# Will this change to a Trainium2 kernel pass its check?

The kernel runs 3 model parts in a row (pythia1b, helium, granmoe) on the 8 cores of one Trainium2 chip. It is written with Tile and Bass and kept as a source tree under src/, which a build step joins into one file. The check builds it, runs it in the instruction-level simulator with the race detector on, and compares the outputs with a reference. The source before the change passes.

## The change

~~~diff
--- a/src/pythia1b/norm.py
+++ b/src/pythia1b/norm.py
@@ -10,18 +10,18 @@
     roots, eps = k.a["norm_scale"], k.a["eps_ln"]
     k.hold(k.dve, k.loaded["x0"])
     first = row_moments(k, stats[:, 0, :, :], moments[:, 0, :], x[:, 0, :])
+    k.hold(k.dve, k.loaded["x2"])
+    third = row_moments(k, stats[:, 1, :, :], moments[:, 1, :], x[:, 2, :])
+    k.hold(k.act, k.loaded["x1"])
+    mean_on_act(k, sums, x[:, 1, :], k.a["junk"])
     k.hold(k.act, first)
     root0 = inverse_root(k, roots[:, 0:1], moments[:, 0, 1:2], 1, eps)
-    normed0 = scale(k, 0, moments[:, 0, 0:1], ALU.subtract, root0)
-    k.hold(k.act, k.loaded["x1"])
-    mean_on_act(k, sums, x[:, 1, :], k.a["junk"])
     squared = squares_on_act(k, sums, x[:, 1, :], k.a["junk"])
-    k.hold(k.dve, k.loaded["x2"])
-    third = row_moments(k, stats[:, 1, :, :], moments[:, 1, :], x[:, 2, :])
     k.hold(k.act, third)
     root2 = inverse_root(k, roots[:, 2:3], moments[:, 1, 1:2], 1, eps)
     k.hold(k.act, squared)
     root1 = inverse_root(k, roots[:, 1:2], sums[:, 2:3], COLUMNS, eps)
+    normed0 = scale(k, 0, moments[:, 0, 0:1], ALU.subtract, root0)
     normed2 = scale(k, 2, moments[:, 1, 0:1], ALU.subtract, root2)
     normed1 = scale(k, 1, sums[:, 1:2], ALU.add, root1)
     k.normed = (normed0, normed1, normed2)
--- a/src/pythia1b/prompt.py
+++ b/src/pythia1b/prompt.py
@@ -12,14 +12,13 @@
     k.act.preload_act_table_set("natural_log_exp_and_others")
     warm(k, 44)
     norm.emit(k)
+    vectors.spread_gains(k)
+    warm(k, 20)
 def projections(k):
     filled = {}
     for n in spread.ROW_ORDER:
         for pair in range(2):
             filled[pair] = spread.transpose(k, n, pair)
-        if n == spread.ROW_ORDER[0]:
-            vectors.spread_gains(k)
-            warm(k, 12)
     rope.tables(k)
     for pair in range(8):
         spread.evacuate(k, pair, filled[pair])
~~~

## Review

The change reorders the norm.py statistics and scales, and moves vectors.spread_gains plus a longer warm from prompt.projections to after norm.emit. Which files make up src/?

~~~text
$ wc -l src/*
    1 src/NAME
  206 src/build.py
   64 src/common/arena.py
   30 src/common/consts.py
   62 src/common/exchange.py
   19 src/common/fold.py
   35 src/common/kit.py
   16 src/common/norms.py
   71 src/common/order.py
   12 src/common/shapes.py
   14 src/common/store.py
   18 src/common/stream.py
   50 src/common/vectors.py
   77 src/granmoe/attend.py
   18 src/granmoe/body.py
   14 src/granmoe/config.py
   20 src/granmoe/finish.py
   14 src/granmoe/load.py
   37 src/granmoe/plan.py
   65 src/granmoe/prepare.py
   53 src/granmoe/project.py
   36 src/helium/body.py
    5 src/helium/config.py
   23 src/helium/down.py
   12 src/helium/finish.py
   32 src/helium/gate_up.py
   18 src/helium/load.py
   24 src/helium/norm.py
   23 src/helium/plan.py
   23 src/main.py
   50 src/pythia1b/attend.py
    8 src/pythia1b/config.py
   30 src/pythia1b/finish.py
   19 src/pythia1b/load.py
   42 src/pythia1b/mlp.py
   27 src/pythia1b/norm.py
   50 src/pythia1b/plan.py
   39 src/pythia1b/project.py
   75 src/pythia1b/prompt.py
   27 src/pythia1b/rope.py
   26 src/pythia1b/second.py
   27 src/pythia1b/spread.py
   86 src/schedule.py
 1598 total
~~~

The listing shows that the pythia1b folder holds norm.py, prompt.py and more. What does norm.py do in the old order, and what does scale write?

~~~text
$ cat -n src/pythia1b/norm.py | sed -n '1,27p'
1	from src.common.kit import ALU
2	from src.common.norms import inverse_root, mean_on_act, row_moments, squares_on_act
3	COLUMNS = 2048
4	def scale(k, n, mean, op, *marks):
5	    x, root = k.a["x"][:, n, :], k.a["norm_scale"][:, n : n + 1]
6	    k.hold(k.dve, *marks)
7	    return k.done("dve", k.dve.tensor_scalar(x, x, mean, root, op, ALU.mult))
8	def emit(k):
9	    x, stats, moments, sums = k.a["x"], k.a["stats"], k.a["moments"], k.a["act_sums"]
10	    roots, eps = k.a["norm_scale"], k.a["eps_ln"]
11	    k.hold(k.dve, k.loaded["x0"])
12	    first = row_moments(k, stats[:, 0, :, :], moments[:, 0, :], x[:, 0, :])
13	    k.hold(k.act, first)
14	    root0 = inverse_root(k, roots[:, 0:1], moments[:, 0, 1:2], 1, eps)
15	    normed0 = scale(k, 0, moments[:, 0, 0:1], ALU.subtract, root0)
16	    k.hold(k.act, k.loaded["x1"])
17	    mean_on_act(k, sums, x[:, 1, :], k.a["junk"])
18	    squared = squares_on_act(k, sums, x[:, 1, :], k.a["junk"])
19	    k.hold(k.dve, k.loaded["x2"])
20	    third = row_moments(k, stats[:, 1, :, :], moments[:, 1, :], x[:, 2, :])
21	    k.hold(k.act, third)
22	    root2 = inverse_root(k, roots[:, 2:3], moments[:, 1, 1:2], 1, eps)
23	    k.hold(k.act, squared)
24	    root1 = inverse_root(k, roots[:, 1:2], sums[:, 2:3], COLUMNS, eps)
25	    normed2 = scale(k, 2, moments[:, 1, 0:1], ALU.subtract, root2)
26	    normed1 = scale(k, 1, sums[:, 1:2], ALU.add, root1)
27	    k.normed = (normed0, normed1, normed2)
~~~

The listing shows prompt.py with 75 lines. What runs before norm.emit and after projections, and which tiles are involved there?

~~~text
$ cat -n src/pythia1b/prompt.py | sed -n '1,75p'
1	from src.common import vectors
2	from src.common.shapes import P
3	from src.granmoe import prepare
4	from src.pythia1b import attend, mlp, norm, project, rope, spread
5	UP_BANKS = (6, 7, 0, 2, 3, 4, 7, 0)
6	def warm(k, count, bank=0):
7	    for _ in range(count):
8	        k.pe.matmul(k.a.f32(bank, P, P), k.a["ident"], k.a["ones"], start=True, stop=True)
9	def front(k):
10	    k.h_a_ready, k.h_m_ready, k.hid_ready, k.turned = [None] * 16, [None] * 16, {}, []
11	    vectors.widen_biases(k)
12	    k.act.preload_act_table_set("natural_log_exp_and_others")
13	    warm(k, 44)
14	    norm.emit(k)
15	def projections(k):
16	    filled = {}
17	    for n in spread.ROW_ORDER:
18	        for pair in range(2):
19	            filled[pair] = spread.transpose(k, n, pair)
20	        if n == spread.ROW_ORDER[0]:
21	            vectors.spread_gains(k)
22	            warm(k, 12)
23	    rope.tables(k)
24	    for pair in range(8):
25	        spread.evacuate(k, pair, filled[pair])
26	        for d in (2 * pair, 2 * pair + 1):
27	            project.values(k, d)
28	            if d == 15:
29	                k.v_filled = k.done("pe", k.v_last)
30	            last = project.channels(k, "w_q", d, project.Q_BANK)
31	            if d == 15:
32	                k.q_filled = k.done("pe", last)
33	            last = project.channels(k, "w_k", d, project.K_BANK)
34	        if pair < 6:
35	            for n in spread.ROW_ORDER:
36	                filled[pair + 2] = spread.transpose(k, n, pair + 2)
37	    k.k_filled = k.done("pe", last)
38	    project.evacuate(k)
39	def attention_and_up(k):
40	    def up(f):
41	        filled[f] = mlp.up(k, f, 1, UP_BANKS[f])
42	    filled = {}
43	    up(0)
44	    up(1)
45	    swapped = [rope.swap(k, name, bank, made[0]) for name, bank, made in (("q_t", 2, k.q_made), ("k_t", 3, k.k_made))]
46	    for name, bank, mark in (("q_t", 2, swapped[0]), ("k_t", 3, swapped[1])):
47	        k.turned.append(rope.turn(k, name, bank, mark))
48	    up(2)
49	    up(3)
50	    banks = (4, 5, 1)
51	    scored = [attend.scores(k, n, banks[n]) for n in range(3)]
52	    powers = [attend.softmax(k, n, banks[n], scored[n]) for n in range(3)]
53	    divided = [attend.divide(k, n, powers[n]) for n in range(3)]
54	    k.act.preload_act_table_set("gelu_apprx_tanh_and_others")
55	    k.softmax_done = divided[-1]
56	    up(4)
57	    up(5)
58	    for f in range(6):
59	        mlp.gelu(k, f, 1, UP_BANKS[f], filled[f])
60	    copied = [attend.transpose(k, m, (5, 1, 6)[m], divided[-1]) for m in range(3)]
61	    up(6)
62	    up(7)
63	    for e in range(2):
64	        attend.mix(k, e, 2 + e, copied[-1])
65	    for f in (6, 7):
66	        mlp.gelu(k, f, 1, UP_BANKS[f], filled[f])
67	def down_second_half(k):
68	    steps = prepare.fold_weights(k)
69	    for d in range(16):
70	        bank = 4 + d % 4
71	        mlp.keep_part(k, d, "send_b", bank, mlp.down(k, d, 1, bank))
72	        if d > 1:
73	            for _ in range(1 + d % 2):
74	                next(steps, None)
75	    k.parts_b = (k.now("act"), k.now("dve"))
~~~

The listing shows common/vectors.py with 50 lines. Which tiles and engines does spread_gains use?

~~~text
$ cat -n src/common/vectors.py | sed -n '1,50p'
1	from concourse import bass
2	from src.common.kit import ALU
3	from src.common.shapes import OWN, P
4	from src.pythia1b.plan import B_DOWN, B_K, B_O, B_OUT, B_Q, B_UP, B_V
5	def load_gains(k):
6	    count = k.small["gains"]
7	    for n, name in enumerate(("g_a", "b_a", "g_m", "b_m")):
8	        v = k.ins["pythia1b_" + name].rearrange("(r c) -> r c", c=1024)
9	        count.mark(k.act.dma_start(out=k.a["rows_ln"][2 * n : 2 * n + 2, :], in_=v))
10	    for row, name in ((0, "helium_g_m"), (8, "granmoe_g_a")):
11	        v = k.ins[name].rearrange("(r c) -> r c", c=OWN)
12	        count.mark(k.act.dma_start(out=k.a["rows_rms"][row : row + v.shape[0], :], in_=v))
13	    for n, name in enumerate(("cos", "sin")):
14	        k.small["trig"].mark(k.act.dma_start(out=k.a["trig_raw"][:, :, n, :], in_=k.ins["pythia1b_" + name].rearrange("(n p) e -> p n e", p=P)))
15	def load_rest(k):
16	    count, raw = k.small["rest"], k.a["bias_raw"]
17	    for name, column in (("b_q", B_Q), ("b_k", B_K)):
18	        v = k.ins["pythia1b_" + name].rearrange("(t p) -> p t", p=P)
19	        yield count.mark(k.sp.dma_start(out=raw[:, column : column + 2], in_=v, allow_slow_non_contiguous=True))
20	    for name, column, width in (("b_v", B_V, 2), ("b_up", B_UP, 8), ("b_o", B_O, 2), ("b_down", B_DOWN, 2)):
21	        v = k.ins["pythia1b_" + name].rearrange("(p j) -> p j", p=P)
22	        yield count.mark(k.sp.dma_start(out=raw[:, column : column + width], in_=v))
23	    for n, name in enumerate(("cos", "sin")):
24	        yield count.mark(k.sp.dma_start(out=k.a["g_trig"][:, n, :], in_=k.ins["granmoe_" + name].broadcast_to([P, 32])))
25	    rank = k.sp.partition_id()
26	    k.is_root = rank < 1
27	    own = k.ins["pythia1b_x"][:, bass.ds(rank * OWN, OWN)].rearrange("(n p) d -> p n d", p=96)
28	    yield count.mark(k.sp.dma_start(out=k.a["x_own"], in_=own))
29	def spread_gains(k):
30	    k.bank(3)
31	    k.hold(k.pe, k.small["gains"].now())
32	    out, column = k.a.bf16(3, P, 88), 0
33	    for name, rows, lanes in (("rows_ln", 8, 8), ("rows_rms", 12, 2)):
34	        source = k.a[name].rearrange("r (q j) -> r j q", j=lanes)
35	        for j in range(lanes):
36	            first = column + rows * j
37	            last = k.pe.transpose(out[:, first : first + rows], source[:, j, :], k.a["ident"][:rows, :rows])
38	        column += rows * lanes
39	    k.hold(k.act, k.done("pe", last))
40	    for first, width, lanes in ((0, 64, 8), (64, 24, 2)):
41	        sorted_in = k.a["gains"][:, first : first + width].rearrange("p (r j) -> p j r", j=lanes)
42	        last = k.act.copy(sorted_in, out[:, first : first + width].rearrange("p (j r) -> p j r", j=lanes))
43	    k.gains_made = k.done("act", last)
44	    k.release(3, k.gains_made)
45	def widen_biases(k):
46	    raw, wide = k.a["bias_raw"], k.a["bias"]
47	    k.hold(k.pool, k.small["rest"].now())
48	    k.settle("pool", k.pool.tensor_copy(wide[:, :B_OUT], raw[:, :B_OUT]))
49	    total = k.pool.tensor_tensor(wide[:, B_OUT:], wide[:, B_O:B_DOWN], wide[:, B_DOWN:B_OUT], ALU.add)
50	    k.biases_made = k.done("pool", total)
~~~

norm.py, prompt.py and vectors.py showed what to check: the holds before sums and moments are read, PE order before bank 3, ACT order before normed0, the gains count read at spread_gains. How does common/norms.py write sums and roots?

~~~text
$ cat -n src/common/norms.py | sed -n '1,16p'
1	from src.common.kit import ACT, ALU
2	def row_moments(k, stats, moments, rows):
3	    n = stats.shape[1]
4	    width = rows.shape[-1] // n
5	    for c in range(n):
6	        last = k.dve.bn_stats(stats[:, c, :], rows[:, c * width : (c + 1) * width])
7	    k.settle("dve", last)
8	    return k.done("dve", k.dve.bn_aggr(moments, stats))
9	def inverse_root(k, out, total, width, eps):
10	    k.settle("act", k.act.activation(out, total, ACT.Ln, bias=eps, scale=1.0 / width))
11	    return k.done("act", k.act.activation(out, out, ACT.Exp, scale=-0.5))
12	def mean_on_act(k, sums, rows, junk):
13	    k.settle("act", k.act.activation(junk, rows, ACT.Identity, accum_out=sums[:, 0:1]))
14	    k.settle("act", k.act.mul(sums[:, 1:2], sums[:, 0:1], -1.0 / rows.shape[-1]))
15	def squares_on_act(k, sums, rows, junk):
16	    return k.done("act", k.act.activation(junk, rows, ACT.Square, bias=sums[:, 1:2], accum_out=sums[:, 2:3]))
~~~

norms.py showed that mean_on_act settles twice on ACT, inverse_root settles between Ln and Exp, and row_moments settles on DVE before bn_aggr. How does common/order.py create and compare counts?

~~~text
$ cat -n src/common/order.py | sed -n '1,71p'
1	from typing import NamedTuple
2	ENGINES = ("pe", "act", "dve", "pool", "sp")
3	class Mark(NamedTuple):
4	    sem: object
5	    value: int
6	    section: str | None
7	class Count:
8	    def __init__(self, k, name, step=1):
9	        self.k, self.sem, self.step, self.value = k, k.tc.alloc_semaphore(name), step, 0
10	    def mark(self, inst):
11	        inst.then_inc(self.sem, self.step)
12	        self.value += self.step
13	        return self.now()
14	    def now(self):
15	        return Mark(self.sem, self.value, self.k.section.name)
16	class Bank:
17	    def __init__(self, number):
18	        self.number, self.free = number, ()
19	class Section:
20	    def __init__(self, k, name, ends):
21	        self.k, self.name, self.ends, self.finished = k, name, ends, {}
22	    def finish(self, names, *marks):
23	        for name in names.split():
24	            self.finished[name] = marks
25	    def __enter__(self):
26	        k = self.k
27	        assert k.section is None
28	        k.section, k.seen = self, {}
29	        for count in k.all_counts():
30	            count.value = 0
31	        for bank in k.banks:
32	            bank.free = ()
33	        k.a.touched.clear()
34	        k.loaded.clear()
35	        self.done = {}
36	        k.tc.no_sync_barrier()
37	        self.critical = k.tc.tile_critical(name=self.name, done=self.done)
38	        self.critical.__enter__()
39	        return self
40	    def __exit__(self, kind, value, trace):
41	        k = self.k
42	        if kind is None:
43	            self.list_done()
44	        k.section = None
45	        stop = self.critical.__exit__(kind, value, trace)
46	        if kind is None:
47	            k.tc.no_sync_barrier()
48	        return stop
49	    def list_done(self):
50	        k = self.k
51	        ends = [k.counts[name].now() for name in self.ends if k.counts[name].value]
52	        lists = {(m.sem, m.value): [] for marks in self.finished.values() for m in marks}
53	        free = {f"bank{b.number}": b.free for b in k.banks}
54	        for name in sorted(k.a.touched):
55	            marks = self.finished.get(name) or free.get(name) or ends
56	            for mark in marks:
57	                assert mark.section == self.name, f"{name}: finished at a mark of section {mark.section}"
58	                lists.setdefault((mark.sem, mark.value), []).append(k.a.whole(name))
59	        for c in k.all_counts():
60	            if c.value:
61	                lists.setdefault((c.sem, c.value), [])
62	        self.done.update(lists)
63	def hold(k, engine, marks):
64	    for mark in marks:
65	        if mark is None:
66	            continue
67	        assert mark.section in (None, k.section.name), f"a mark of section {mark.section} is waited for in {k.section.name}"
68	        key = (id(engine), id(mark.sem))
69	        if k.seen.get(key, 0) < mark.value:
70	            engine.wait_ge(mark.sem, mark.value)
71	            k.seen[key] = mark.value
~~~

order.py showed that a hold emits wait_ge on the engine unless that engine has already waited for as much on the same semaphore, and that a section resets the counts. How does kit.py define settle, done, hold, bank and release?

~~~text
$ cat -n src/common/kit.py | sed -n '1,35p'
1	from concourse import mybir
2	from src.common.order import ENGINES, Bank, Count, Section, hold
3	from src.common.stream import Stream
4	ALU = mybir.AluOpType
5	ACT = mybir.ActivationFunctionType
6	class Kit:
7	    def __init__(self, tc, arena, ins, outs):
8	        self.tc, self.nc, self.a, self.ins, self.outs = tc, tc.nc, arena, ins, outs
9	        self.pe, self.act, self.dve = tc.nc.tensor, tc.nc.scalar, tc.nc.vector
10	        self.pool, self.sp = tc.nc.gpsimd, tc.nc.sync
11	        self.counts = {name: Count(self, "count_" + name) for name in ENGINES}
12	        self.banks = [Bank(b) for b in range(8)]
13	        self.section, self.seen = None, {}
14	        self.stream = Stream(self)
15	        self.small = {name: Count(self, "small_" + name, step=16) for name in ("gains", "trig", "rest")}
16	        self.loaded, self.ports = {}, {}
17	    def all_counts(self):
18	        return [*self.counts.values(), *self.stream.slots, *self.small.values()]
19	    def open(self, name, ends=("pe", "act", "dve")):
20	        return Section(self, name, ends)
21	    def hold(self, engine, *marks):
22	        hold(self, engine, marks)
23	    def done(self, engine, inst):
24	        return self.counts[engine].mark(inst)
25	    def settle(self, engine, inst):
26	        mark = self.done(engine, inst)
27	        self.hold(getattr(self, engine), mark)
28	        return mark
29	    def now(self, engine):
30	        return self.counts[engine].now()
31	    def bank(self, number):
32	        self.hold(self.pe, *self.banks[number].free)
33	        self.banks[number].free = ()
34	    def release(self, number, *marks):
35	        self.banks[number].free += marks
~~~

kit.py showed that bank holds PE on the release marks, and that small counts step by 16 per DMA. In which order does schedule.py run the loads, front and projections, and where is load_gains emitted?

~~~text
$ cat -n src/schedule.py | sed -n '1,80p'
1	from src.common import consts, exchange, store, vectors
2	from src.common.exchange import arrival
3	from src.common.fold import rows_from_tiles
4	from src.granmoe import body as g_body
5	from src.granmoe import finish as g_finish
6	from src.granmoe import load as g_load
7	from src.granmoe import prepare, project
8	from src.helium import body as h_body
9	from src.helium import load as h_load
10	from src.pythia1b import finish, load, prompt, second
11	def run(k):
12	    with k.open("constants", ends=("pool",)):
13	        consts.emit(k)
14	        prepare.constants(k)
15	    with k.open("stack") as section:
16	        layer_one(k)
17	        layer_two(k)
18	        layer_three(k)
19	        section.finish("w_o w_down", k.down_a_done)
20	        section.finish("x w_v w_q w_k h_a h_m", k.up_done)
21	        section.finish("w_gate", k.gate_up_done)
22	        store.rows_landed(k, section, "rows_b", "rows_b", exchange.sent(k, "part_h1"))
23	        section.finish("rows_a", k.piece_a)
24	    store.prompt_rows(k, 1, "rows_b")
25	    with k.open("rows") as section:
26	        store.rows_landed(k, section, "rows_a", "rows_a")
27	    store.prompt_rows(k, 0, "rows_a")
28	    with k.open("final"):
29	        g_finish.fold(k, 1)
30	        exchange.all_sent(k)
31	    store.decoded(k)
32	    with k.open("last") as section:
33	        store.rows_landed(k, section, "rows_h", "rows_h")
34	    store.helium_rows(k)
35	def layer_one(k):
36	    x = load.prompt(k)
37	    k.stream.load(k.act, *x[1])
38	    k.stream.feed([x[0], x[2]])
39	    vectors.load_gains(k)
40	    projections = load.projections(k)
41	    k.stream.feed(projections[:1], k.loaded["x0"])
42	    k.stream.feed(projections[1:2], k.loaded["x1"])
43	    small = vectors.load_rest(k)
44	    for big in projections[2:] + load.up(k):
45	        k.stream.feed([big])
46	        next(small, None)
47	    list(small)
48	    k.stream.feed(load.out(k) + g_load.projections(k) + g_load.past(k, "k_past", "k_past"))
49	    prompt.front(k)
50	    prompt.projections(k)
51	    up = h_load.up_low(k) + h_load.up_high(k)
52	    k.stream.feed(h_load.gate(k) + up[:1], k.k_filled)
53	    prompt.attention_and_up(k)
54	    k.hold(k.pool, k.softmax_done)
55	    project.clear(k)
56	    prompt.down_second_half(k)
57	    exchange.scatter_parts(k, "part_b", "send_b", "recv_b", *k.parts_b)
58	    second.turn_keys(k)
59	    exchange.signal(k, "turned", k.keys_read)
60	    k.stream.feed(up[1:2], arrival(k, "part_b"), exchange.sent(k, "part_b"))
61	    prepare.repeat_keys(k)
62	    k.folded_b = finish.fold(k, 1, "b", 4)
63	    exchange.gather(k, "y", exchange.flat(k.a["own_b"]), k.a["recv_y"], k.folded_b, arrival(k, "turned"))
64	    second.up_first_half(k)
65	    k.stream.feed(up[2:] + h_load.down(k), arrival(k, "y"), exchange.sent(k, "y"), k.up_done)
66	    second.down_first_half(k)
67	    exchange.scatter_parts(k, "part_a", "send_a", "recv_a", *k.parts_a)
68	    k.stream.feed(g_load.past(k, "v_past", "v_stage") + g_load.output(k), arrival(k, "part_a"), exchange.sent(k, "part_a"))
69	def layer_two(k):
70	    h_body.gate_and_up(k)
71	    exchange.to_root(k, [exchange.rows_job(k, "rows_b", "piece_b", "rows_b", k.piece_b, arrival(k, "part_a"))])
72	    exchange.signal(k, "gated", k.gate_up_done)
73	    h_body.down_first(k)
74	    exchange.gather(k, "x", k.a["send_x"], k.a["recv_x"], k.shared, k.parts_cleared)
75	    h_body.down_lane(k, 0)
76	    exchange.scatter_lane(k, "part_h0", "send_h", 0, "recv_h0", *k.parts_h, arrival(k, "gated"))
77	    k.values_made = [prepare.sort_values(k, engine, lane) for engine, lane in (("dve", 0), ("dve", 1), ("act", 2))]
78	    h_body.down_lane(k, 1)
79	    k.values_made.append(prepare.sort_values(k, "act", 3))
80	    exchange.scatter_lane(k, "part_h1", "send_h", 1, "recv_h1", *k.parts_h)
~~~

schedule.py showed that load_gains is emitted before prompt.front, so the gains count is complete at spread_gains in both orders. Which banks does project.py use, in particular banks 0 and 3 that warm and spread_gains fill?

~~~text
$ cat -n src/pythia1b/project.py | sed -n '1,39p'
1	from src.common.kit import ACT, ALU
2	from src.common.shapes import OWN, P, T, TILES, by_tile
3	from src.pythia1b.config import LANES, ROWS
4	from src.pythia1b.plan import B_K, B_Q
5	Q_BANK, K_BANK = 2, 4
6	def values(k, d):
7	    w = by_tile(k.a["w_v"], LANES)
8	    if d == 0:
9	        k.bank(0)
10	        k.bank(1)
11	    k.hold(k.pe, k.h_a_ready[d], k.loaded[f"w_v{d // 8}"])
12	    pair, single = k.a.f32(0, P, 2, OWN), k.a.f32(1, P, OWN)
13	    for n in range(ROWS):
14	        out = pair[:, n, :] if n < 2 else single
15	        k.v_last = k.pe.matmul(out, k.a["h_a"][:, d, n * P : (n + 1) * P], w[:, d, :], start=d == 0 and n != 1, stop=d == TILES - 1, skip_group_check=True)
16	def channels(k, name, d, bank):
17	    w = by_tile(k.a[name], LANES)
18	    k.hold(k.pe, k.loaded[f"{name}{d // 8}"])
19	    for e in range(2):
20	        if d == 0:
21	            k.bank(bank + e)
22	        last = k.pe.matmul(k.a.f32(bank + e, P, T), w[:, d, e * P : (e + 1) * P], k.a["h_a"][:, d, :], start=d == 0, stop=d == TILES - 1)
23	    return last
24	def evacuate(k):
25	    k.q_made, k.k_made = [None] * 2, [None] * 2
26	    k.hold(k.act, k.q_filled, k.biases_made)
27	    k.hold(k.dve, k.k_filled, k.biases_made)
28	    for e in range(2):
29	        bias = k.a["bias"][:, B_Q + e : B_Q + e + 1]
30	        k.q_made[e] = k.done("act", k.act.activation(k.a["q_t"][:, e, :], k.a.f32(Q_BANK + e, P, T), ACT.Identity, bias=bias, scale=1.0))
31	        k.release(Q_BANK + e, k.q_made[e])
32	        bias = k.a["bias"][:, B_K + e : B_K + e + 1]
33	        k.k_made[e] = k.done("dve", k.dve.tensor_scalar(k.a["k_t"][:, e, :], k.a.f32(K_BANK + e, P, T), bias, None, ALU.add))
34	        k.release(K_BANK + e, k.k_made[e])
35	    k.hold(k.act, k.v_filled)
36	    k.act.copy(k.a["v_r"][:, 0:2, :], k.a.f32(0, P, 2, OWN))
37	    k.v_ready = k.done("act", k.act.copy(k.a["v_r"][:, 2, :], k.a.f32(1, P, OWN)))
38	    k.release(0, k.v_ready)
39	    k.release(1, k.v_ready)
~~~

project.py showed that channels calls bank(3) at d equal to 0 and so waits for the gains copies, and that values calls bank(0) while warm also writes bank 0 on PE. Columns of moments and norm_scale are now touched concurrently. Where does lib define the SBUF overlap rule for them?

~~~text
$ grep -rnE '[Rr]ace.?[Dd]etect|DataRace|SemaphoreRace|PsumBankConflict' lib/concourse
(library or docs, not printed)
~~~

The grep pointed to race_detector.pyi. What does that stub say of overlap between accesses and of PsumBankConflict?

~~~text
$ cat -n lib/concourse/race_detector.pyi | sed -n '1,80p'
(library or docs, not printed)
~~~

race_detector.pyi lines 44 to 49 describe PsumBankConflict: two engines touch the same PSUM bank inside one 32-partition quadrant without any order between them, reads counted too and whichever bytes they touch, or Tensor Engine matmuls of different row tiles write it. Line 17 imports AccessFootprint from memory_access_tracker. What does memory_access_tracker say of byte ranges?

~~~text
$ grep -rnE 'class AccessFootprint|byte|overlap|stride|partition' lib/concourse/memory_access_tracker.pyi
(library or docs, not printed)
~~~

memory_access_tracker.pyi lines 20 to 44 showed that the footprint of an SBUF or PSUM access is made of partitions and of bytes in each; distinct columns of moments and norm_scale are distinct bytes. Counts and waits are worked through on the printed lines. The question left is whether the check of the changed kernel agrees.

## Verdict

1. The change puts x2's bn_stats on DVE and x1's mean on ACT before root0, delays normed0 until after third, and moves spread_gains and 20 warm matmuls ahead of the transposes on PE.
2. Blocking: ACT waits x1 and first; DVE waits x0, x2, root0. PE waits the gains count; the ACT copies wait PE. No cycle appears on these lines.
3. Lost waits: normed0 still holds root0, and root0 follows first through the DVE count. row_moments settles bn_stats before x is overwritten. ACT settles the mean before Square reads sums; root1 follows squared, whose count the Ln settle of root2 already passed.
4. Concurrent columns: bn_aggr writes moments[:, 1] while ACT reads moments[:, 0]; ACT writes roots columns 1 and 2 while DVE reads column 0. The columns are distinct bytes, so these do not meet.
5. Banks: spread_gains uses bank 3, released with gains_made; channels calls bank(3). Warm uses bank 0 on PE, as does values.
6. The gains count is complete before spread_gains is emitted. The weightiest risk, step 4, is closed; the kernel likely passes.

Forecast: passes.

## The check

~~~text
tile_stack_pythia1b_helium_granmoe.py: 41 modules, 1433 lines
Relative error of output 0 in the simulator: 4.123e-03
Relative error of output 1 in the simulator: 4.886e-03
Relative error of output 2 in the simulator: 4.886e-03
1 passed
~~~

## What the pass rests on

The run passed and src/ holds the changed kernel; step 3 of the verdict named the DVE wait on root0 before normed0. Does any other hold on ACT precede normed0 on DVE in the changed norm.py?

~~~text
$ cat -n src/pythia1b/norm.py | sed -n '1,27p'
1	from src.common.kit import ALU
2	from src.common.norms import inverse_root, mean_on_act, row_moments, squares_on_act
3	COLUMNS = 2048
4	def scale(k, n, mean, op, *marks):
5	    x, root = k.a["x"][:, n, :], k.a["norm_scale"][:, n : n + 1]
6	    k.hold(k.dve, *marks)
7	    return k.done("dve", k.dve.tensor_scalar(x, x, mean, root, op, ALU.mult))
8	def emit(k):
9	    x, stats, moments, sums = k.a["x"], k.a["stats"], k.a["moments"], k.a["act_sums"]
10	    roots, eps = k.a["norm_scale"], k.a["eps_ln"]
11	    k.hold(k.dve, k.loaded["x0"])
12	    first = row_moments(k, stats[:, 0, :, :], moments[:, 0, :], x[:, 0, :])
13	    k.hold(k.dve, k.loaded["x2"])
14	    third = row_moments(k, stats[:, 1, :, :], moments[:, 1, :], x[:, 2, :])
15	    k.hold(k.act, k.loaded["x1"])
16	    mean_on_act(k, sums, x[:, 1, :], k.a["junk"])
17	    k.hold(k.act, first)
18	    root0 = inverse_root(k, roots[:, 0:1], moments[:, 0, 1:2], 1, eps)
19	    squared = squares_on_act(k, sums, x[:, 1, :], k.a["junk"])
20	    k.hold(k.act, third)
21	    root2 = inverse_root(k, roots[:, 2:3], moments[:, 1, 1:2], 1, eps)
22	    k.hold(k.act, squared)
23	    root1 = inverse_root(k, roots[:, 1:2], sums[:, 2:3], COLUMNS, eps)
24	    normed0 = scale(k, 0, moments[:, 0, 0:1], ALU.subtract, root0)
25	    normed2 = scale(k, 2, moments[:, 1, 0:1], ALU.subtract, root2)
26	    normed1 = scale(k, 1, sums[:, 1:2], ALU.add, root1)
27	    k.normed = (normed0, normed1, normed2)
~~~

norm.py lines 11 to 24 showed DVE waits on x0 and x2 and its own settles before normed0, while root0 on line 24 is the ACT mark passed to its hold. The question is how the kernel likely fails when that mark is taken out.

The mark root0 on norm.py line 24 makes DVE wait until ACT's Exp has written norm_scale column 0 before tensor_scalar reads it for normed0. The lines before it make DVE wait for x0, x2 and its own bn_stats, none of which orders ACT's write. With the x2 statistics now run first, ACT has likely finished column 0 by the time DVE reads it, so values would likely be right, but nothing orders the pair, so the race detector should raise a RaceCondition on norm_scale.

~~~diff
--- a/src/pythia1b/norm.py
+++ b/src/pythia1b/norm.py
@@ -21,7 +21,7 @@
     root2 = inverse_root(k, roots[:, 2:3], moments[:, 1, 1:2], 1, eps)
     k.hold(k.act, squared)
     root1 = inverse_root(k, roots[:, 1:2], sums[:, 2:3], COLUMNS, eps)
-    normed0 = scale(k, 0, moments[:, 0, 0:1], ALU.subtract, root0)
+    normed0 = scale(k, 0, moments[:, 0, 0:1], ALU.subtract)
     normed2 = scale(k, 2, moments[:, 1, 0:1], ALU.subtract, root2)
     normed1 = scale(k, 1, sums[:, 1:2], ALU.add, root1)
     k.normed = (normed0, normed1, normed2)
~~~

Likely a data race: a RaceCondition between the ACT Exp that writes norm_scale column 0 and the DVE tensor_scalar of normed0 that reads it. An uninitialized read is less likely.

~~~text
tile_stack_pythia1b_helium_granmoe.py: 41 modules, 1433 lines
E   concourse.bass_interp.WorkerFailure: Worker process crashed during simulation: 1 (exit code 1), 2 (exit code 1), 3 (exit code 1), 4 (exit code 1), 5 (exit code 1), 6 (exit code 1), 7 (exit code 1), 8 (exit code 1)
E   Worker 1 raised RuntimeError: Attempt to read data for sbuf tensor timed_kernel/norm_scale_270 (id: 36) accessed memory that's uninitialized [len(self.mem_ids) = 105]
E   caused by RuntimeError: in instruction I-303: OpDebugInfo(OpDebugInfoData { op_name: None, tensorizer_id: None, filename: Some("tile_stack_pythia1b_helium_granmoe.py"), lineno: Some(1042), bass_funcname: Some("pythia1b_norm__scale"), kernel_name: Some("test_tile_stack_pythia1b_helium_granmoe:timed_kernel"), 
E   (The other workers' errors are in this exception's `raised`, and on stderr.)
1 failed
~~~

## Why

In src/pythia1b/norm.py the change emits normed0 after the x2 statistics and all three inverse roots, but scale still receives root0, a mark on ACT's count semaphore. DVE therefore waits for ACT's Exp on norm_scale column 0 before tensor_scalar reads it. The changed kernel passed; with root0 removed from that call alone, worker 1 stopped on an uninitialized read of norm_scale in scale. The runs do not isolate the moved spread_gains or the other waits.

The verdict was right, but the try's forecast of a RaceCondition slipped in supposing that ACT had likely written column 0 by then; the read found uninitialized bytes.

In the source before the change and in the version that passed, scale for normed0 held DVE for root0; taking that mark from the latter, with the x2 statistics still ahead, failed.

Read before the verdict: src/pythia1b/norm.py:1-27, src/pythia1b/prompt.py:1-75, src/common/vectors.py:1-50, src/common/norms.py:1-16, src/common/order.py:1-71, src/common/kit.py:1-35, src/schedule.py:1-80, src/pythia1b/project.py:1-39, lib/concourse/race_detector.pyi:1-80.
